# Will this change to a Trainium2 kernel pass its check?

The kernel runs 3 model parts in a row (lintf, moonenc, read2) on the 8 cores of one Trainium2 chip. It is written with Tile and Bass and kept as a source tree under src/, which a build step joins into one file. The check builds it, runs it in the instruction-level simulator with the race detector on, and compares the outputs with a reference. The source before the change passes.

## The change

~~~diff
--- a/src/moonenc/attend.py
+++ b/src/moonenc/attend.py
@@ -3,25 +3,24 @@
 from src.moonenc import config as C
 def heads(K, l):
     pe, act, dve, M, T = K.pe, K.act, K.dve, K.m, K.mm
-    x = M.qkvA
+    x, pe0 = M.qkvA, l * C.PE_B
     pe.wait_ge(T.land_qkv[l], 16)
-    k0, k1, q = (banks.half(K.pairs, n)[:52] for n in (4, 5, 6))
-    for n, out in enumerate((k0, k1)):
-        mm.turn(pe, K.c.ident, [(out[:, i * P : (i + 1) * P], x[:, 3 * n + i, 52:104]) for i in range(3)]).then_inc(T.peB, 1)
-    mm.turn(pe, K.c.ident, [(q[:, i * P : (i + 1) * P], x[:, i, 0:52]) for i in range(6)]).then_inc(T.peB, 1)
-    dve.wait_ge(T.peB, l * C.PE_B + 1)
-    dve.tensor_copy(M.kT[:52, :384], k0[:, :384]).then_inc(T.dvB, 1)
-    act.wait_ge(T.peB, l * C.PE_B + 2)
+    k0, k1, q0, q1 = (banks.half(K.pairs, n)[:52] for n in (4, 5, 7, 6))
+    for out, tiles, cols in ((k0, range(3), slice(52, 104)), (k1, range(3, 6), slice(52, 104)), (q0, range(1), slice(0, 52)), (q1, range(1, 6), slice(0, 52))):
+        pairs = [(out[:, n * P : (n + 1) * P], x[:, i, cols]) for n, i in enumerate(tiles)]
+        mm.turn(pe, K.c.ident, pairs).then_inc(T.peB, 1)
+    act.wait_ge(T.peB, pe0 + 2)
     act.activation(M.kT[:52, 384:], k1[:, :384], AF.Copy).then_inc(T.acB, 1)
-    dve.wait_ge(T.peB, l * C.PE_B + 3)
-    dve.tensor_copy(M.qT[:52], q[:, :768]).then_inc(T.dvB, 1)
+    for n, (dst, src) in enumerate(((M.kT[:52, :384], k0[:, :384]), (M.qT[:52, :P], q0[:, :P]), (M.qT[:52, P:], q1[:, : 5 * P]))):
+        dve.wait_ge(T.peB, pe0 + (1, 3, 4)[n])
+        dve.tensor_copy(dst, src).then_inc(T.dvB, 1)
 def moved(l, i):
     on_act = sum(t <= i for t in C.ON_ACT)
     return l * len(C.ON_ACT) + on_act, l * (6 - len(C.ON_ACT)) + i + 1 - on_act
 def scores(K, l, i):
     pe, M, T = K.pe, K.m, K.mm
-    if i == 0:
-        pe.wait_ge(T.dvB, l * C.DV_B + 2)
+    if i < 2:
+        pe.wait_ge(T.dvB, l * C.DV_B + 2 + i)
         pe.wait_ge(T.acB, l * C.AC_B + 1)
     if i >= 2:
         pe.wait_ge(T.ex, 6 * l + i - 1)
@@ -71,16 +70,15 @@
     dve.wait_ge(T.ex, 6 * l + 6)
     dve.reciprocal(M.rs[:], M.rs[:]).then_inc(T.dvB, 1)
     dve.wait_ge(T.va, 6 * l + 6)
-    dve.wait_ge(T.dvB, l * C.DV_B + 3)
+    dve.wait_ge(T.dvB, l * C.DV_B + 4)
     out = banks.bank(K.pairs, 6)[:, :312].rearrange("p (i e) -> p i e", e=52)
     dve.tensor_tensor(M.mix[:], out, M.rs[:].unsqueeze(2).to_broadcast([P, 6, 52]), OP.mult).then_inc(T.dvB, 1)
-    pool.wait_ge(T.dvB, l * C.DV_B + 4)
+    pool.wait_ge(T.dvB, l * C.DV_B + 5)
     exchange.scatter(pool, M.mixA[:], M.mix[:], T.land_mix[l], getattr(T, f"out_mix{l}"), "R (S r) i e -> S (i r) R e", r=16)
 def run(K, l):
     def spin(count):
         warm.spin(K.pe, K.c.ident, banks.bank(K.pairs, 7), count)
     heads(K, l)
-    spin(1)
     for i in range(2):
         scores(K, l, i)
         row_max(K, l, i)
--- a/src/moonenc/config.py
+++ b/src/moonenc/config.py
@@ -7,6 +7,6 @@
 GAIN, VEC = 32, 32
 ROW = 64
 PE_A, AC_A, DV_A, PO_A = 5, 5, 12, 1
-PE_B, AC_B, DV_B = 3, 1, 4
+PE_B, AC_B, DV_B = 4, 1, 5
 PE_C, AC_C, DV_C, PO_C = 8, 5, 9, 1
 
--- a/src/moonenc/program.py
+++ b/src/moonenc/program.py
@@ -34,21 +34,23 @@
         project.turn_by_position(K, l)
         if l == 0:
             late.window(K, LC.LATE_WINDOWS[1])
+            spin(4, 5)
             late.send(K, 0)
             late.wait_all(K, K.pe, LC.LATE_WINDOWS[1].stop)
         else:
             fill.window(K, WINDOWS[2])
+            spin(4, 2)
             fill.wait_all(K, K.pe, WINDOWS[2].stop)
         attend.run(K, l)
         if l == 0:
             late.window(K, LC.LATE_WINDOWS[2])
-            mlp.merge(K, l, lambda: late.window(K, LC.LATE_WINDOWS[3]))
+            mlp.merge(K, l, lambda: (late.window(K, LC.LATE_WINDOWS[3]), spin(5, 3)))
             late.send(K, 1)
             late.wait_all(K, K.pe, 12)
         else:
             fill.window(K, WINDOWS[3])
             late.total(K, 1)
-            mlp.merge(K, l, lambda: (fill.window(K, WINDOWS[4]), K.pe.wait_ge(K.lm.y, 3)))
+            mlp.merge(K, l, lambda: (fill.window(K, WINDOWS[4]), spin(4, 2), K.pe.wait_ge(K.lm.y, 3)))
             fill.wait_all(K, K.pe, WINDOWS[4].stop)
         mlp.hidden(K, l)
         mlp.second(K, l)
--- a/src/read2/program.py
+++ b/src/read2/program.py
@@ -1,9 +1,11 @@
+from src.common import banks, warm
 from src.read2 import combine, fill, mlp, readout
 from src.read2.config import WINDOWS
 def enter(K):
     K.dve.wait_ge(K.mm.dvC, 18)
     mlp.enter(K)
     fill.window(K, WINDOWS[5])
+    warm.spin(K.pe, K.c.ident, banks.bank(K.pairs, 4), 5)
     mlp.hidden(K)
     mlp.partial(K)
     fill.window(K, WINDOWS[6])
~~~

## Review

The change splits the query transposes in attend.py over two banks, 7 and 6, adds dummy spins on banks 4 and 5 and raises PE_B and DV_B. What does the unchanged src/moonenc/attend.py do, in particular with bank 6 and with the counts of dvB and peB?

~~~text
$ cat -n src/moonenc/attend.py | sed -n '1,80p'
1	from src.common import banks, exchange, mm, softmax, warm
2	from src.common.names import AF, OP, P
3	from src.moonenc import config as C
4	def heads(K, l):
5	    pe, act, dve, M, T = K.pe, K.act, K.dve, K.m, K.mm
6	    x = M.qkvA
7	    pe.wait_ge(T.land_qkv[l], 16)
8	    k0, k1, q = (banks.half(K.pairs, n)[:52] for n in (4, 5, 6))
9	    for n, out in enumerate((k0, k1)):
10	        mm.turn(pe, K.c.ident, [(out[:, i * P : (i + 1) * P], x[:, 3 * n + i, 52:104]) for i in range(3)]).then_inc(T.peB, 1)
11	    mm.turn(pe, K.c.ident, [(q[:, i * P : (i + 1) * P], x[:, i, 0:52]) for i in range(6)]).then_inc(T.peB, 1)
12	    dve.wait_ge(T.peB, l * C.PE_B + 1)
13	    dve.tensor_copy(M.kT[:52, :384], k0[:, :384]).then_inc(T.dvB, 1)
14	    act.wait_ge(T.peB, l * C.PE_B + 2)
15	    act.activation(M.kT[:52, 384:], k1[:, :384], AF.Copy).then_inc(T.acB, 1)
16	    dve.wait_ge(T.peB, l * C.PE_B + 3)
17	    dve.tensor_copy(M.qT[:52], q[:, :768]).then_inc(T.dvB, 1)
18	def moved(l, i):
19	    on_act = sum(t <= i for t in C.ON_ACT)
20	    return l * len(C.ON_ACT) + on_act, l * (6 - len(C.ON_ACT)) + i + 1 - on_act
21	def scores(K, l, i):
22	    pe, M, T = K.pe, K.m, K.mm
23	    if i == 0:
24	        pe.wait_ge(T.dvB, l * C.DV_B + 2)
25	        pe.wait_ge(T.acB, l * C.AC_B + 1)
26	    if i >= 2:
27	        pe.wait_ge(T.ex, 6 * l + i - 1)
28	    for n in range(2):
29	        out = K.pairs[i % 2][:, n, :384]
30	        last = pe.matmul(out, M.qT[:, i * P : (i + 1) * P], M.kT[:, n * 384 : (n + 1) * 384], start=True, stop=True)
31	    last.then_inc(T.sc, 1)
32	def row_max(K, l, i):
33	    K.dve.wait_ge(K.mm.sc, 6 * l + i + 1)
34	    softmax.minus_max(K.dve, K.m.nm[:, i : i + 1], K.pairs[i % 2][:, :, :384]).then_inc(K.mm.mx, 1)
35	def weights(K, l, i):
36	    act, M, T = K.act, K.m, K.mm
37	    act.wait_ge(T.mx, 6 * l + i + 1)
38	    if i >= 2:
39	        act.wait_ge(T.tn, 6 * l + i - 1)
40	    pr = M.pr[:, i % 2, :].rearrange("p (n k) -> p n k", n=2)
41	    softmax.exps(act, pr, K.pairs[i % 2][:, :, :384], M.nm[:, i : i + 1], M.rs[:, i : i + 1]).then_inc(T.ex, 1)
42	def turned(K, l, i):
43	    pe, T = K.pe, K.mm
44	    pe.wait_ge(T.ex, 6 * l + i + 1)
45	    if i >= 2:
46	        a, d = moved(l, i - 2)
47	        pe.wait_ge(T.eva, a)
48	        pe.wait_ge(T.evd, d)
49	    out = banks.half(K.pairs, 4 + i % 2)
50	    pr = K.m.pr[:, i % 2, :]
51	    mm.turn(pe, K.c.ident, [(out[:, t * P : (t + 1) * P], pr[:, t * P : (t + 1) * P]) for t in range(6)]).then_inc(T.tn, 1)
52	def out_of_psum(K, l, i):
53	    T, src, dst = K.mm, banks.half(K.pairs, 4 + i % 2)[:, :768], K.m.pT[:, i % 2].rearrange("p t q -> p (t q)")
54	    engine = K.act if i in C.ON_ACT else K.dve
55	    engine.wait_ge(T.tn, 6 * l + i + 1)
56	    if i >= 2:
57	        engine.wait_ge(T.va, 6 * l + i - 1)
58	    if i in C.ON_ACT:
59	        K.act.activation(dst, src, AF.Copy).then_inc(T.eva, 1)
60	    else:
61	        K.dve.tensor_copy(dst, src).then_inc(T.evd, 1)
62	def values(K, l, i):
63	    pe, M, T = K.pe, K.m, K.mm
64	    a, d = moved(l, i)
65	    pe.wait_ge(T.eva, a)
66	    pe.wait_ge(T.evd, d)
67	    out = banks.bank(K.pairs, 6)[:, i * 52 : (i + 1) * 52]
68	    mm.chain(pe, out, [(M.pT[:, i % 2, t, :], M.qkvA[:, t, 104:156]) for t in range(6)]).then_inc(T.va, 1)
69	def divided(K, l):
70	    dve, pool, M, T = K.dve, K.pool, K.m, K.mm
71	    dve.wait_ge(T.ex, 6 * l + 6)
72	    dve.reciprocal(M.rs[:], M.rs[:]).then_inc(T.dvB, 1)
73	    dve.wait_ge(T.va, 6 * l + 6)
74	    dve.wait_ge(T.dvB, l * C.DV_B + 3)
75	    out = banks.bank(K.pairs, 6)[:, :312].rearrange("p (i e) -> p i e", e=52)
76	    dve.tensor_tensor(M.mix[:], out, M.rs[:].unsqueeze(2).to_broadcast([P, 6, 52]), OP.mult).then_inc(T.dvB, 1)
77	    pool.wait_ge(T.dvB, l * C.DV_B + 4)
78	    exchange.scatter(pool, M.mixA[:], M.mix[:], T.land_mix[l], getattr(T, f"out_mix{l}"), "R (S r) i e -> S (i r) R e", r=16)
79	def run(K, l):
80	    def spin(count):
~~~

Lines 1 to 80 show the old query turn filling half 6 for bank 6, one dvB wait at lines 23 to 25 and values on bank 6 at line 67; the run body is cut at line 80. Hazards so far: bank 7 holding q0 against spins in run, scores reading qT early, shifted peB and dvB counts, new spins on live banks. Where do the spins in run stand?

~~~text
$ cat -n src/moonenc/attend.py | sed -n '79,120p'
79	def run(K, l):
80	    def spin(count):
81	        warm.spin(K.pe, K.c.ident, banks.bank(K.pairs, 7), count)
82	    heads(K, l)
83	    spin(1)
84	    for i in range(2):
85	        scores(K, l, i)
86	        row_max(K, l, i)
87	    spin(3)
88	    for i in range(C.TILES):
89	        weights(K, l, i)
90	        if i and i - 1 in C.ON_ACT:
91	            out_of_psum(K, l, i - 1)
92	        if i + 2 < C.TILES:
93	            scores(K, l, i + 2)
94	            row_max(K, l, i + 2)
95	        turned(K, l, i)
96	        if i not in C.ON_ACT:
97	            out_of_psum(K, l, i)
98	        if i:
99	            values(K, l, i - 1)
100	    values(K, l, C.TILES - 1)
101	    divided(K, l)
102	    K.act.preload_act_table(AF.Gelu_apprx_tanh)
~~~

In run, spin(3) on bank 7 at line 87 follows scores 0 and 1, so with the change the PE has waited for dvB plus 3 before it. With the change dvB gets three copies, the reciprocal and the product, five as DV_B says; peB gets four. What does src/moonenc/program.py order around the new spins on banks 4 and 5?

~~~text
$ cat -n src/moonenc/program.py | sed -n '1,70p'
1	from src.common import banks, warm
2	from src.lintf import config as LC
3	from src.lintf import late
4	from src.moonenc import attend, mlp, normed, project
5	from src.moonenc import config as C
6	from src.read2 import fill
7	from src.read2.config import WINDOWS
8	def prepare(K):
9	    K.pool.memset(K.m.hM[96:, 3, :], 1.0).then_inc(K.mm.vec, 1)
10	    for n, t in enumerate((K.m.qT, K.m.kT)):
11	        K.pool.wait_ge(K.mm.vec, 3 + n)
12	        K.pool.memset(t[:], 0.0).then_inc(K.mm.vec, 1)
13	def run(K):
14	    M, T = K.m, K.mm
15	    def spin(bank, count):
16	        warm.spin(K.pe, K.c.ident, banks.bank(K.pairs, bank), count)
17	    for n, sends in (("ready", 1), ("mix", 1), ("h", 4), ("p", 4)):
18	        K.pool.wait_ge(getattr(K.lm, "out_" + n), 16 * sends)
19	    K.pool.sem_inc(T.vec, 1)
20	    for e in (K.pe, K.act, K.dve):
21	        e.wait_ge(T.vec, 6)
22	    fill.wait_all(K, K.pe, WINDOWS[0].stop)
23	    for l in range(2):
24	        K.dve.wait_ge(K.lm.y if l == 0 else T.dvC, 1 if l == 0 else C.DV_C)
25	        normed.rows(K, M.x0 if l == 0 else M.x[:], T.dvA, T.poA, l * C.PO_A, l * C.DV_A)
26	        if l == 0:
27	            late.window(K, LC.LATE_WINDOWS[0])
28	        else:
29	            fill.window(K, WINDOWS[1])
30	            spin(4, 3)
31	        normed.turned(K, M.hT, C.GAIN + 2 * l, 0, T.peA, T.acA, T.dvA, l * C.PE_A, l * C.AC_A, l * C.DV_A)
32	        spin(4, 2)
33	        project.sums(K, l)
34	        project.turn_by_position(K, l)
35	        if l == 0:
36	            late.window(K, LC.LATE_WINDOWS[1])
37	            late.send(K, 0)
38	            late.wait_all(K, K.pe, LC.LATE_WINDOWS[1].stop)
39	        else:
40	            fill.window(K, WINDOWS[2])
41	            fill.wait_all(K, K.pe, WINDOWS[2].stop)
42	        attend.run(K, l)
43	        if l == 0:
44	            late.window(K, LC.LATE_WINDOWS[2])
45	            mlp.merge(K, l, lambda: late.window(K, LC.LATE_WINDOWS[3]))
46	            late.send(K, 1)
47	            late.wait_all(K, K.pe, 12)
48	        else:
49	            fill.window(K, WINDOWS[3])
50	            late.total(K, 1)
51	            mlp.merge(K, l, lambda: (fill.window(K, WINDOWS[4]), K.pe.wait_ge(K.lm.y, 3)))
52	            fill.wait_all(K, K.pe, WINDOWS[4].stop)
53	        mlp.hidden(K, l)
54	        mlp.second(K, l)
~~~

program.py line 16 calls warm.spin, from src/common/warm.py. What does a spin write, in how many columns, and does it wait or increment anything?

~~~text
$ cat -n src/common/warm.py | sed -n '1,20p'
1	from src.common.names import P
2	def spin(pe, ident, bank, count):
3	    out = bank.rearrange("p (n c) -> p n c", c=P)
4	    rhs = ident[:].unsqueeze(1).to_broadcast([P, 4, P])
5	    for _ in range(count):
6	        pe.matmul(out, ident[:], rhs, start=True, stop=True)
~~~

program.py imports src/moonenc/mlp.py, where merge takes the lambda that the change extends by a spin. Where in merge does the lambda run, and which banks are live there and later in hidden and second?

~~~text
$ cat -n src/moonenc/mlp.py | sed -n '1,75p'
1	from src.common import banks, mm, warm
2	from src.common.names import AF, OP, P
3	from src.common.stream import RING
4	from src.moonenc import config as C
5	from src.moonenc import normed
6	from src.order import N
7	def wait_load(K, name):
8	    n = N["m." + name]
9	    K.pe.wait_ge(K.ring[n % RING], 16 * (n // RING + 1))
10	def merge(K, l, meanwhile):
11	    pe, dve, M, T = K.pe, K.dve, K.m, K.mm
12	    pe0, dv0 = l * C.PE_C, l * C.DV_C
13	    pe.wait_ge(T.land_mix[l], 16)
14	    x = M.mixA[:].rearrange("p s e -> p (s e)").rearrange("p (c b) -> p b c", b=4)
15	    out = banks.half(K.pairs, 0)
16	    mm.turn(pe, K.c.ident, [(out[: C.KP, b * C.OWN : (b + 1) * C.OWN], x[:, b, :]) for b in range(4)]).then_inc(T.peC, 1)
17	    dve.wait_ge(T.peC, pe0 + 1)
18	    dve.tensor_copy(M.mT[:].rearrange("p b t -> p (b t)"), out[: C.KP, : 4 * C.OWN]).then_inc(T.dvC, 1)
19	    wait_load(K, f"wo{l}")
20	    warm.spin(pe, K.c.ident, banks.bank(K.pairs, 6), 1)
21	    pe.wait_ge(T.dvC, dv0 + 1)
22	    acc = banks.bank(K.pairs, 1)[: C.OWN, : C.D]
23	    mm.chain(pe, acc, [(M.mT[:, b, :], M.w["o"][:, b, :]) for b in range(C.KB)]).then_inc(T.peC, 1)
24	    dve.wait_ge(T.peC, pe0 + 2)
25	    dve.tensor_tensor(M.x[:], acc, M.x0 if l == 0 else M.x[:], OP.add).then_inc(T.dvC, 1)
26	    dve.wait_ge(T.dvC, dv0 + 2)
27	    meanwhile()
28	    normed.rows(K, M.x[:], T.dvC, T.poC, l * C.PO_C, dv0 + 2)
29	    normed.turned(K, M.hM, C.GAIN + 2 * l + 1, 1, T.peC, T.acC, T.dvC, pe0 + 2, l * C.AC_C, dv0 + 2)
30	def hidden(K, l):
31	    pe, act, M, T = K.pe, K.act, K.m, K.mm
32	    wait_load(K, f"up{l}")
33	    wait_load(K, f"b_up{l}")
34	    warm.spin(pe, K.c.ident, banks.bank(K.pairs, 6), 1)
35	    pe.wait_ge(T.dvC, l * C.DV_C + 8)
36	    pe.wait_ge(T.acC, l * C.AC_C + 2)
37	    m = 0
38	    for g, count in enumerate(C.UP):
39	        acc = banks.bank(K.pairs, 4 + g)
40	        for n in range(count):
41	            pairs = []
42	            for b in range(C.KB):
43	                k = C.KP + (b == C.KB - 1)
44	                pairs.append((M.up[:k, b, :].rearrange("p (c m) -> p m c", m=C.HB)[:, m + n, :], M.hM[:k, b, :]))
45	            last = mm.chain(pe, acc[:, n * C.OWN : (n + 1) * C.OWN], pairs)
46	        last.then_inc(T.peC, 1)
47	        act.wait_ge(T.peC, l * C.PE_C + 5 + g)
48	        dst = M.hid[:, m : m + count, :].rearrange("p m t -> p (m t)")
49	        act.activation(dst, acc[:, : count * C.OWN], AF.Gelu_apprx_tanh).then_inc(T.acC, 1)
50	        m += count
51	    act.preload_act_table(AF.Exp)
52	def second(K, l):
53	    pe, dve, M, T = K.pe, K.dve, K.m, K.mm
54	    acc = banks.bank(K.pairs, 0)[: C.OWN, : C.D]
55	    row = slice(C.ROW, C.ROW + 1)
56	    wait_load(K, "b_dn")
57	    mm.chain(pe, acc, [(K.c.ones[row, : C.OWN], K.c.rows[row, l * C.D : (l + 1) * C.D])], stop=False)
58	    wait_load(K, f"dn{l}")
59	    m = 0
60	    for g, count in enumerate(C.UP):
61	        pe.wait_ge(T.acC, l * C.AC_C + 3 + g)
62	        last = mm.chain(pe, acc, [(M.hid[:, m + n, :], M.dn[:, m + n, :]) for n in range(count)], start=False, stop=g == 2)
63	        m += count
64	    last.then_inc(T.peC, 1)
65	    dve.wait_ge(T.peC, l * C.PE_C + 8)
66	    dve.tensor_tensor(M.x[:] if l == 0 else M.y[:], acc, M.x[:], OP.add).then_inc(T.dvC, 1)
~~~

program.py line 34 calls turn_by_position in src/moonenc/project.py ahead of the new spin on bank 4. Which engine reads banks 2 to 4 there?

~~~text
$ cat -n src/moonenc/project.py | sed -n '1,60p'
1	from src.common import banks, exchange, mm
2	from src.common.names import AF, OP
3	from src.common.stream import RING
4	from src.moonenc import config as C
5	from src.order import N
6	def tables(K):
7	    pool, c, M = K.pool, K.c, K.mm
8	    for n in ("cos", "sin"):
9	        pool.wait_ge(K.ring[N["m." + n] % RING], 16 * (N["m." + n] // RING + 1))
10	    pool.tensor_scalar(c.turn[:, 0], c.turn_raw[:], C.SCALE, None, OP.mult).then_inc(M.vec, 1)
11	    pool.tensor_copy(c.turn[:, 1], c.turn_raw[:]).then_inc(M.vec, 1)
12	def sums(K, l):
13	    pe, M, T = K.pe, K.m, K.mm
14	    pe.wait_ge(T.dvA, l * C.DV_A + 6)
15	    pe.wait_ge(T.acA, l * C.AC_A + 2)
16	    for n, name in enumerate("qkv"):
17	        load = N[f"m.w{name}{l}"]
18	        pe.wait_ge(K.ring[load % RING], 16 * (load // RING + 1))
19	        mm.chain(pe, banks.bank(K.pairs, 2 + n)[: C.OWN, : C.D], [(M.hT[:, b, :], M.w[name][:, b, :]) for b in range(C.KB)]).then_inc(T.peA, 1)
20	def turn_by_position(K, l):
21	    act, dve, pool, M, T = K.act, K.dve, K.pool, K.m, K.mm
22	    pe0, ac0, dv0 = l * C.PE_A, l * C.AC_A, l * C.DV_A
23	    qk = K.pairs[1][: C.OWN, :, : C.D].rearrange("p t (h e) -> p t h e", e=C.E)
24	    for n in range(2):
25	        act.wait_ge(T.peA, pe0 + 3 + n)
26	        act.activation(M.qkv[:, :, n, 32:], qk[:, n, :, 32:], AF.Copy, scale=C.SCALE if n == 0 else 1.0).then_inc(T.acA, 1)
27	    v = banks.bank(K.pairs, 4)[: C.OWN, : C.D].rearrange("p (h e) -> p h e", e=C.E)
28	    act.wait_ge(T.peA, pe0 + 5)
29	    act.activation(M.qkv[:, :, 2, :], v, AF.Copy).then_inc(T.acA, 1)
30	    src = qk[:, :, :, :32].rearrange("p t h (m two) -> p two t h m", two=2)
31	    dst = M.qkv[:, :, 0:2, :32].rearrange("p h t (m two) -> p two t h m", two=2)
32	    cos, sin = (K.c.turn[:, :, n, :].unsqueeze(2).to_broadcast([C.OWN, 2, 8, 16]) for n in range(2))
33	    dve.wait_ge(T.vec, 2)
34	    dve.wait_ge(T.acA, ac0 + 4)
35	    for n, (part, table) in enumerate(((0, cos), (1, sin), (1, cos), (0, sin))):
36	        dve.tensor_tensor(M.tmp[:, n], src[:, part], table, OP.mult).then_inc(T.dvA, 1)
37	    for n, op in enumerate((OP.subtract, OP.add)):
38	        dve.wait_ge(T.dvA, dv0 + 8 + 2 * n)
39	        dve.tensor_tensor(dst[:, n], M.tmp[:, 2 * n], M.tmp[:, 2 * n + 1], op).then_inc(T.dvA, 1)
40	    pool.wait_ge(T.dvA, dv0 + 12)
41	    pool.wait_ge(T.acA, ac0 + 5)
42	    src = M.qkv[:].rearrange("p h t e -> p h (t e)")
43	    exchange.scatter(pool, M.qkvA[:], src, T.land_qkv[l], getattr(T, f"out_qkv{l}"), "R (i r) S c -> S (R r) i c", r=16)
~~~

The main risk is now named: project.py line 29 has ACT read the value sums from bank 4, and two of the new spins on bank 4, one in each layer, stand before heads waits for land_qkv. program.py imports src/lintf/late.py. What does late.window make the PE wait for, and which engines take part?

~~~text
$ cat -n src/lintf/late.py | sed -n '1,60p'
1	from src.common import banks, exchange, gaps, mm
2	from src.common.names import AF, OP, P
3	from src.lintf import config as C
4	def columns(n):
5	    return slice(C.NEXT + C.LATE_N * n, C.NEXT + C.LATE_N * (n + 1))
6	def window(K, units):
7	    pe, act, dve, L, M = K.pe, K.act, K.dve, K.l, K.lm
8	    for u in units:
9	        i, at = u // 2, columns(u % 2)
10	        gaps.wait_bank(pe, M.bd, M.ba, C.LATE, u)
11	        acc = banks.bank(K.pairs, C.LATE[u][0])[:, : C.LATE_N]
12	        mm.chain(pe, acc, [(L.hid[:, m, i * P : (i + 1) * P], L.wd[:, m, at]) for m in range(4)]).then_inc(M.bp, 1)
13	        if C.LATE[u][1] == "dve":
14	            dve.wait_ge(M.bp, u + 1)
15	            dve.tensor_copy(L.part[:, i, at], acc).then_inc(M.bd, 1)
16	        else:
17	            act.wait_ge(M.bp, u + 1)
18	            act.activation(L.part[:, i, at], acc, AF.Copy).then_inc(M.ba, 1)
19	def send(K, half):
20	    pool, L, M = K.pool, K.l, K.lm
21	    pool.wait_ge(K.mm.land_qkv0, 16)
22	    gaps.wait_all(pool, M.bd, M.ba, C.LATE, 6 * half + 6)
23	    tiles, at = slice(3 * half, 3 * half + 3), slice(C.NEXT, C.D)
24	    mark = M.land_b1 if half else M.land_b0
25	    exchange.scatter(pool, L.got[:, tiles, at], L.part[:, tiles, at], mark, M.out_b, "R (S r) i c -> S (R r) i c", r=16)
26	def total(K, pair):
27	    pe, dve, L, M, c = K.pe, K.dve, K.l, K.lm, K.c
28	    pe.wait_ge(M.land_b0, 16)
29	    pe.wait_ge(M.land_b1, 16)
30	    row = slice(C.ROW_D, C.ROW_D + 1)
31	    for n in range(2):
32	        at = columns(n)
33	        pairs = [(c.ones[row, :96], c.rows[row, at])] + [(c.pick[:, 80 - 16 * i : 176 - 16 * i], L.got[:, i, at]) for i in range(6)]
34	        acc = banks.bank(K.pairs, 2 * pair + n)[:96, : C.LATE_N]
35	        mm.chain(pe, acc, pairs).then_inc(M.bs, 1)
36	        dve.wait_ge(M.bs, n + 1)
37	        dve.tensor_tensor(L.y[:, at], acc, L.x2[:, at], OP.add).then_inc(M.y, 1)
38	def wait_all(K, engine, units):
39	    gaps.wait_all(engine, K.lm.bd, K.lm.ba, C.LATE, units)
~~~

program.py takes window and wait_all of layer 1 from src/read2/fill.py. What does fill.window put on PE, ACT and DVE?

~~~text
$ cat -n src/read2/fill.py | sed -n '1,70p'
1	from src.common import banks, gaps, mm
2	from src.common.names import AF, P
3	from src.common.stream import RING
4	from src.read2 import config as C
5	from src.order import N
6	def wait_all(K, engine, units):
7	    gaps.wait_all(engine, K.rm.fd, K.rm.fa, C.FILL, units)
8	def turns(K, units):
9	    pe, R = K.pe, K.r
10	    for u in units:
11	        g, b = (u // 4, u % 4) if u < 24 else (u - 24, 4)
12	        gaps.wait_bank(pe, K.rm.fd, K.rm.fa, C.FILL, u)
13	        load = N[f"r.tab{g}"]
14	        pe.wait_ge(K.ring[load % RING], 16 * (load // RING + 1))
15	        out = banks.half(K.pairs, C.FILL[u][0])
16	        if b < 4:
17	            pairs = [(out[:, t * P : (t + 1) * P], R.tab[:, g * C.TILES + t, b * P : (b + 1) * P]) for t in range(C.TILES)]
18	        else:
19	            pairs = [(out[64 * (t // 4) : 64 * (t // 4) + 64, (t % 4) * P : (t % 4 + 1) * P], R.tab[:, g * C.TILES + t, 512:]) for t in range(C.TILES)]
20	        mm.turn(pe, K.c.ident, pairs).then_inc(K.rm.fp, 1)
21	def out(K, units, engine):
22	    R = K.r
23	    for u in units:
24	        if C.FILL[u][1] != engine:
25	            continue
26	        g, b = (u // 4, u % 4) if u < 24 else (u - 24, 4)
27	        src = banks.half(K.pairs, C.FILL[u][0])
28	        dst, src = (R.tabT[:, C.SLOT[g], b, :], src) if b < 4 else (R.tab4[:, g, :], src[:, :512])
29	        if engine == "dve":
30	            K.dve.wait_ge(K.rm.fp, u + 1)
31	            K.dve.tensor_copy(dst, src).then_inc(K.rm.fd, 1)
32	        else:
33	            K.act.wait_ge(K.rm.fp, u + 1)
34	            K.act.activation(dst, src, AF.Copy).then_inc(K.rm.fa, 1)
35	def window(K, units):
36	    turns(K, units)
37	    out(K, units, "act")
38	    out(K, units, "dve")
~~~

late.py and fill.py both call src/common/gaps.py for wait_all with a DVE and an ACT mark. How does that file turn a unit count into waits?

~~~text
$ cat -n src/common/gaps.py | sed -n '1,40p'
1	def moved(table, u):
2	    engine = table[u][1]
3	    return engine, sum(e == engine for _, e in table[: u + 1])
4	def wait_out(engine, dve_mark, act_mark, table, u):
5	    by, count = moved(table, u)
6	    engine.wait_ge(dve_mark if by == "dve" else act_mark, count)
7	def wait_all(engine, dve_mark, act_mark, table, units):
8	    for by, mark in (("dve", dve_mark), ("act", act_mark)):
9	        engine.wait_ge(mark, sum(e == by for _, e in table[:units]))
10	def wait_bank(engine, dve_mark, act_mark, table, u):
11	    before = [w for w in range(u) if table[w][0] == table[u][0]]
12	    if before:
13	        wait_out(engine, dve_mark, act_mark, table, before[-1])
~~~

WINDOWS is imported in src/moonenc/program.py and src/read2/program.py from src/read2/config.py. Which unit ranges do the fill windows 0 to 7 hold?

~~~text
$ cat -n src/read2/config.py | sed -n '1,40p'
1	D, WIDE, EXTRA, HID, OWN, EPS = 576, 416, 160, 192, 16, 1e-6
2	KB, KP = 6, 96
3	GROUPS, TILES = 6, 8
4	HALF = 288
5	SLOT = (1, 2, 3, 0, 4, 5)
6	_WINDOWS = (
7	    ((5, "act"), (6, "dve"), (5, "act")),
8	    ((5, "act"), (7, "act")), ((5, "act"), (7, "dve"), (6, "dve"), (5, "act"), (7, "dve"), (6, "act")), ((4, "act"),),
9	    ((5, "act"), (7, "act"), (6, "act")),
10	    ((5, "act"), (7, "act"), (6, "act"), (5, "dve"), (7, "dve"), (6, "dve")), ((6, "act"), (7, "dve"), (6, "act"), (7, "dve")),
11	    ((6, "act"), (7, "dve"), (6, "act"), (7, "dve"), (6, "act")),
12	)
13	FILL = sum(_WINDOWS, ())
14	_ENDS = [sum(map(len, _WINDOWS[: n + 1])) for n in range(len(_WINDOWS))]
15	WINDOWS = [range(end - len(w), end) for w, end in zip(_WINDOWS, _ENDS)]
~~~

The program file imports LATE_WINDOWS from src/lintf/config.py. Which unit ranges do the late windows 0 to 3 hold?

~~~text
$ cat -n src/lintf/config.py | sed -n '1,40p'
1	D, TILES, KB, EPS = 1024, 6, 8, 1e-5
2	HALF = 384
3	OWN = 96
4	PIECES = ((0, 1), (1, 1), (2, 2), (4, 2))
5	SENDS = ((0, 2), (2, 2), (4, 1), (5, 1))
6	NEXT, LATE_N = 416, 304
7	LATE = ((5, "act"), (7, "act"), (6, "act"), (5, "act"), (7, "dve"), (6, "act"), (5, "dve"), (7, "dve"), (4, "act"), (5, "dve"), (7, "act"), (6, "act"))
8	LATE_WINDOWS = (range(0, 3), range(3, 7), range(7, 10), range(10, 12))
9	G_A, B_A, G_M, B_M = ([4 * j + v for j in range(8)] for v in range(4))
10	B_UP = 48
11	VEC, VEC_UP = 0, 64
12	ROW_O, ROW_D, ROW_QK = 0, 32, 96
~~~

Layer 0 and the spin at program.py fill window 2 look closed: late unit 6 waits for unit 3 and fill unit 8 for unit 5, both ACT copies behind line 29 of project.py. In layer 1 fill unit 11 lets ACT read bank 4, while units 12 to 14 wait for units 8, 9 and 10. Before the suspect spin the PE passes merge lines 13 to 25 and late.total, and waits in merge for the load of wo1 through K.ring; no printed line waits for fill unit 11 between lines 49 and 51 of program.py. mlp.py takes N from src/order.py. Where in src/order.py does the load of wo1 stand, and which marks precede it?

~~~text
$ grep -rnE . src/order.py
1:EARLY = ("l.g_a", "l.b_a", "l.g_m", "l.b_m")
2:FIRST = (
3:    "l.x0", "l.x1", "l.x2", "l.x3", "l.x4", "l.x5", "l.b_q", "l.b_k", "l.wq", "l.wk", "l.wv", "l.b_v",
4:    "l.b_o", "l.wo0", "l.wo1", "l.b_mup", "l.wu", "l.wd", "l.b_mdown",
5:    "m.g_a0", "m.g_m0", "m.g_a1", "m.g_m1", "m.b_dn",
6:)
7:OWN = ("l.xo", "m.cos", "m.sin")
8:REST = (
9:    ("lm", "land_mix", 16), ("lm", "out_mix", 16), "m.up0", "m.b_up0",
10:    ("lm", "land_h3", 16), ("lm", "out_h", 64), "m.wq0", "m.wk0", "m.wv0", "m.wo0", "r.tab0",
11:    ("lm", "land_p3", 16), ("lm", "out_p", 64), "m.dn0",
12:    ("mm", "land_qkv0", 16), ("mm", "out_qkv0", 16), "r.tab1", "m.wq1", "m.wk1", "m.wv1",
13:    ("mm", "land_mix0", 16), ("mm", "out_mix0", 16), "r.tab2", ("mm", "peC", 2), "m.wo1", ("mm", "peC", 7), "m.up1", "m.b_up1",
14:    ("mm", "peC", 8), "m.dn1", ("mm", "land_qkv1", 16), ("mm", "out_qkv1", 16), "r.tab3", "r.tab4",
15:    ("mm", "land_mix1", 16), ("mm", "out_mix1", 16), "r.tab5", "r.gate", "r.up", "r.wd", "r.g_m", "r.g_out",
16:)
17:N = {name: n for n, name in enumerate(EARLY + FIRST + OWN + tuple(x for x in REST if isinstance(x, str)))}
~~~

order.py line 13 showed that the load of wo1 waits for peC 2, which is no ACT mark. No printed wait covers fill unit 11 before the spin. Does the check report that conflict?

## Verdict

1. The change splits the query turn over banks 7 and 6, raises PE_B to 4 and DV_B to 5, and adds spins on banks 4 and 5.
2. Counts: attend.py gives four peB and five dvB increments per layer. Scores 0 and 1 wait for dvB plus 2 and plus 3. spin(3) on bank 7 and values on bank 6 follow that wait. Closed.
3. Spins before heads: ACT reads bank 4 at project.py line 29. Late unit 6 waits for ACT unit 3, fill unit 8 for ACT unit 5; both copies follow line 29 on ACT. Closed.
4. Layer 0 spin on bank 5: late unit 9 is copied by DVE before mlp.py line 18, and line 21 makes the PE wait for that dvC increment. Closed.
5. read2 spin on bank 4: second (mlp.py line 61) has waited for the ACT reads of hidden. Closed.
6. Layer 1 spin(4, 2) in merge: fill unit 11, window 3, has ACT read bank 4. Before, fill.wait_all at program.py line 52 came before hidden wrote bank 4. The spin now stands ahead of it. Units 12, 13 and 14 wait for units 8, 9 and 10. The wo1 load rests on peC 2, the tab3 load on land_qkv1 and out_qkv1. None follows the copy of unit 11.
7. That PE write against the ACT read is unordered and weighs most: data race.

Forecast: data race.

## The check

~~~text
tile_stack_lintf_moonenc_read2.py: 41 modules, 1647 lines
E   concourse.bass_interp.WorkerRaceCondition: Worker process crashed during simulation: 1 (exit code 1), 2 (exit code 1), 3 (exit code 1), 4 (exit code 1), 5 (exit code 1), 6 (exit code 1), 7 (exit code 1), 8 (exit code 1)
E   Worker 1 raised bass_rust.PsumBankConflict: PSUM bank conflict (core 0): PE WRITE(pair2) and the earlier Activation READ(pair2) both use PSUM bank 4, partitions 0-31, and nothing orders them: the earlier instruction is Activation instruction #111 and engine PE is only synchronized with Activation instructions through #110. Two engines may not access one 2048-byte PSUM bank within the same 32-partition quadrant at the same time, reads included and whether or not their bytes overlap (here partitions 0-127 on Activation and 0-127 on PE): the bank is one single-ported RAM per partition and the hardware does not arbitrate. On trn2 the NEFF runs to completion and NRT reports TRAINIUM_NC_ERROR_TYPE_PSUM_COLLISION (NRT_EXEC_COMPLETED_WITH_ERR, code 1004), a colliding read can return corrupted data and a colliding Activation or DVE write is mostly dropped; measured for every pairing of a PE write, an Activation read or write and a DVE read or write in one block, clean across quadrants and across banks. Order the two with a semaphore wait, or put them on different banks. (neuron-cc's sched
E   Prior Instruction I-2027 : ACT Activation wait:S[r_fp]>=12 out=[dt.bfloat16@timed_kernel/r_tabT_173_set+15360:[[24576, 128], [1, 1024]]] in=[dt.bfloat16@pair2_set:[[2048, 128], [1, 1024]], 0, 1, 0] func=ActivationFunctionType.Copy  update:S[r_fa]++1 layer=timed_kernel
E   Current Instruction I-2101 :  PE Matmult out=[dt.float32@pair2_set:[[1024, 128], [1, 512]]] in=[dt.bfloat16@timed_kernel/c_ident_94_set:[[128, 128], [0, 4], [1, 128]], dt.bfloat16@timed_kernel/c_ident_94_set:[[128, 128], [1, 128]]] start_tensor_calc=True stop_tensor_calc=True tile_size=(128, 128) tile_position=(0, 0)  layer=timed_kernel
E   Prior READ AP: PhysicalAccessPattern(ap=[[2048, 128], [1, 1024]], offset=0, dtype=dt.bfloat16, dynamic_ap_info=None, memref='pair2', memsetref='pair2_set', shape_register=None, bass_ap=None)
E   Current WRITE AP: PhysicalAccessPattern(ap=[[1024, 128], [1, 512]], offset=0, dtype=dt.float32, dynamic_ap_info=None, memref='pair2', memsetref='pair2_set', shape_register=None, bass_ap=None)
E   Prior Instruction Traceback:
E     File "test_sim_stack_lintf_moonenc_read2.py", line 1161, in test_tile_stack_lintf_moonenc_read2
E       _rtest()
E     File "test_sim_stack_lintf_moonenc_read2.py", line 867, in test_tile_stack_lintf_moonenc_read2
E       _ret = tile_stack_lintf_moonenc_read2_kernel(tc, ins, outs)
E     File "src/main.py:12, in tile_stack_lintf_moonenc_read2_kernel
E       schedule__run(tc, ins, outs)
E     File "src/schedule.py:62, in schedule__run
E       moonenc_program__run(K)
E     File "src/moonenc/program.py:51, in moonenc_program__run
E       read2_fill__window(K, read2_config__WINDOWS[3])
E     File "src/read2/fill.py:37, in read2_fill__window
E       read2_fill__out(K, units, "act")
E     File "src/read2/fill.py:34, in read2_fill__out
E       K.act.activation(dst, src, common_names__AF.Copy).then_inc(K.rm.fa, 1)
E   Current Instruction Traceback:
E     File "test_sim_stack_lintf_moonenc_read2.py", line 1161, in test_tile_stack_lintf_moonenc_read2
E       _rtest()
E     File "test_sim_stack_lintf_moonenc_read2.py", line 867, in test_tile_stack_lintf_moonenc_read2
E       _ret = tile_stack_lintf_moonenc_read2_kernel(tc, ins, outs)
E     File "src/main.py:12, in tile_stack_lintf_moonenc_read2_kernel
E       schedule__run(tc, ins, outs)
E     File "src/schedule.py:62, in schedule__run
E       moonenc_program__run(K)
E     File "src/moonenc/program.py:53, in moonenc_program__run
E       moonenc_mlp__merge(K, l, lambda: (read2_fill__window(K, read2_config__WINDOWS[4]), spin(4, 2), K.pe.wait_ge(K.lm.y, 3)))
E     File "src/moonenc/mlp.py:27, in moonenc_mlp__merge
E       meanwhile()
E     File "src/moonenc/program.py:53, in <lambda>
E       moonenc_mlp__merge(K, l, lambda: (read2_fill__window(K, read2_config__WINDOWS[4]), spin(4, 2), K.pe.wait_ge(K.lm.y, 3)))
E     File "src/moonenc/program.py:16, in spin
E       common_warm__spin(K.pe, K.c.ident, common_banks__bank(K.pairs, bank), count)
E     File "src/common/warm.py:6, in common_warm__spin
E       pe.matmul(out, ident[:], rhs, start=True, stop=True)
E   (The other workers' errors are in this exception's `raised`, and on stderr.)
1 failed
~~~

## Finding the cause

The check did report the conflict: ACT instruction I-2027, the copy of fill unit 11, against PE instruction I-2101, the spin in merge of layer 1, both on bank 4. Bank 0 has its last reader before that spin in the mT copy at mlp.py line 18, which the PE awaits at line 21. Does the kernel pass with that spin on bank 0?

The message names a PE write of bank 4 by the spin called at program.py line 53 and the earlier ACT read of bank 4 called at line 51, fill.py line 34. That read waits for r_fp 12, so it is fill unit 11, the single unit (4, "act") of window 3. The units 12, 13 and 14 of window 4 make the PE wait for the units 8, 9 and 10 on banks 5, 7 and 6, so the PE has seen ACT through unit 10 and not through unit 11. The wait for unit 11, fill.wait_all for window 4, stands behind merge. The change put spin(4, 2) into the lambda of merge, ahead of that wait. On bank 0 the last read before the spin is the DVE copy to mT at mlp.py line 18, for whose dvC increment the PE waits at line 21.

~~~diff
--- a/src/moonenc/program.py
+++ b/src/moonenc/program.py
@@ -50,7 +50,7 @@
         else:
             fill.window(K, WINDOWS[3])
             late.total(K, 1)
-            mlp.merge(K, l, lambda: (fill.window(K, WINDOWS[4]), spin(4, 2), K.pe.wait_ge(K.lm.y, 3)))
+            mlp.merge(K, l, lambda: (fill.window(K, WINDOWS[4]), spin(0, 2), K.pe.wait_ge(K.lm.y, 3)))
             fill.wait_all(K, K.pe, WINDOWS[4].stop)
         mlp.hidden(K, l)
         mlp.second(K, l)
~~~

The kernel likely passes. The two spin matmuls then write bank 0 after its DVE read at mlp.py line 18 has been awaited, and second writes that bank later on the same engine. The other spins were traced to waits that cover the readers of their banks.

~~~text
tile_stack_lintf_moonenc_read2.py: 41 modules, 1647 lines
Relative error of output 0 in the simulator: 3.094e-03
Relative error of output 1 in the simulator: 3.559e-03
Relative error of output 2 in the simulator: 8.994e-03
1 passed
~~~

## Why

In layer 1, fill unit 11 is turned into bank 4 and copied out by ACT at src/read2/fill.py line 34, which increments fa. The change put spin(4, 2) into the lambda of merge, after that copy in the program and ahead of fill.wait_all for window 4. Units 12, 13 and 14 wait for units 8, 9 and 10, not for unit 11. The run stopped with PsumBankConflict on bank 4, ACT I-2027 against PE I-2101. With this spin alone moved to bank 0, whose mT copy the PE awaits at src/moonenc/mlp.py line 21, the check passed.

In these runs, a PE write to bank 4 placed between unit 11's ACT copy and the PE's wait for it failed, while the writes of hidden to bank 4 behind that wait held.

Read before the verdict: src/moonenc/attend.py:1-80, src/moonenc/attend.py:79-120, src/moonenc/program.py:1-70, src/common/warm.py:1-20, src/moonenc/mlp.py:1-75, src/moonenc/project.py:1-60, src/lintf/late.py:1-60, src/read2/fill.py:1-70, src/common/gaps.py:1-40, src/read2/config.py:1-40, src/lintf/config.py:1-40.
